# Will this change to a Trainium2 kernel pass its check?

The kernel runs 3 model parts in a row (fnetl, yuan, dsdec) on the 8 cores of one Trainium2 chip. It is written with Tile and Bass and kept as a source tree under src/, which a build step joins into one file. The check builds it, runs it in the instruction-level simulator with the race detector on, and compares the outputs with a reference. The source before the change passes.

## The change

~~~diff
--- a/src/dsdec/stage_cache.py
+++ b/src/dsdec/stage_cache.py
@@ -3,7 +3,8 @@
 from src.common.layout import cols
 from src.dsdec.config import KC, TILES
 ALU, BF = mybir.AluOpType, mybir.dt.bfloat16
-def turn_tiles(kit, banks, jobs):
+FED_AFTER = 4
+def turn_tiles(kit, banks, jobs, **fed):
     nc, a, pe = kit.nc, kit.arena, kit.pe
     left = []
     for n, (dst, tiles, rows) in enumerate(jobs):
@@ -17,6 +18,8 @@
         line, engine = (kit.dve, nc.vector) if n % 2 else (kit.act, nc.scalar)
         copy = nc.vector.tensor_copy if n % 2 else nc.scalar.copy
         pe.hold(engine, pe.tick(ins))
+        if fed and n == FED_AFTER:
+            kit.stream.feed(**fed, after=(pe, pe.n))
         left.append((line, line.tick(copy(dst, out))))
 def turn(kit, b, banks):
     a, pe, act, dve = kit.arena, kit.pe, kit.act, kit.dve
@@ -37,7 +40,7 @@
         m3, cos = a["M3"][:64, 0:64], a["TURN3"][:64, 0:1]
         dve.tick(nc.vector.scalar_tensor_tensor(m3, a["CB"][:64, IDENT : IDENT + 64], cos, a["M3"][:64, 64:128], ALU.mult, ALU.add))
         jobs = [(a["WUKT"][:, h, :], [a["WUK"][:, k, 128 * h : 128 * h + 128] for k in range(KC)], 128) for h in range(2)]
-        turn_tiles(kit, range(7), jobs + sequence_jobs(kit, b))
+        turn_tiles(kit, range(7), jobs + sequence_jobs(kit, b), until="WU3:1")
         s.last()
         s.ends(pe, *a.get("WUK", "CB", f"LAT{b}", f"ROT{b}"))
         s.ends(act, *a.get("WUKT", f"LATT{b}", f"ROTT{b}"))
--- a/src/fnetl/stage_ffn.py
+++ b/src/fnetl/stage_ffn.py
@@ -70,6 +70,9 @@
         s.ends(dve, *a.get("TABF", "CB"))
         nc.scalar.preload_act_table(GELU)
         kit.stream.feed(until="CSN", after=(pe, 2))
+        pe.hold(nc.gpsimd, 2)
+        pool.chain()
+        pool.tick(nc.gpsimd.nop())
         dve.hold(nc.tensor, bias_done)
         filled = up(kit, ODD, (0, 1, 2, 3))
         down(kit, s, ODD, (4, 5, 6, 7, 0, 1, 2, 3), filled)
--- a/src/schedule.py
+++ b/src/schedule.py
@@ -42,8 +42,11 @@
     stage_rows.partial(kit)
     exchange.send(to_partner(lambda rank: a["PS"][:, 1 - rank % 2], a["PX"][:]))
     stage_rows.run(kit)
-    exchange.send(*halves(kit, "X1B"))
-    stage_ffn.odd(kit)
+    with exchange.over(*a.get("IN0", "IN1")):
+        odd, even = halves(kit, "X1B")
+        exchange.send(odd)
+        stage_ffn.odd(kit)
+        exchange.send(even)
     with exchange.over(*a.get("SUM0", "GZ", "RATEZ", "SUME")):
         exchange.send(scatter(a["OUT0"][:], a["SUM0"][:]))
         stage_ffn.even_up(kit)
@@ -55,15 +58,21 @@
 def yuan(kit):
     a, exchange, send = kit.arena, kit.exchange, kit.exchange.send
     with exchange.over(*a.get("SUM0", "SUM1", "IN0", "IN1", "RATE")):
+        sums, inputs = [list(parts) for parts in (scatter_parts(kit), halves(kit, "H2T"))]
         stage_attention.run(kit)
-        send(*scatter_parts(kit))
+        exchange.start(sums[0])
+        exchange.arrive(block=True)
+        exchange.start(sums[1])
+        exchange.arrive()
         stage_norm.even(kit)
-        yuan_norm.run(kit)
-        exchange.start(*halves(kit, "H2T"), gather(a["LNR"][:, 80:120], a["RATE"][:]))
+        yuan_norm.first(kit)
+        exchange.start(inputs[0])
         stage_norm.even_scaled(kit)
         stage_cache.turn(kit, 2, (4, 7, 5, 6))
         stage_norm.rows(kit, 3)
-        exchange.arrive(1, block=True)
+        yuan_norm.second(kit)
+        exchange.start(inputs[1], gather(a["LNR"][:, 80:120], a["RATE"][:]))
+        exchange.arrive(1)
         yuan_ffn.first(kit)
         exchange.arrive()
     send(rows_to_root(kit, 0, a["Y0R"][:80, :], lambda rows: rows))
--- a/src/yuan/stage_ffn.py
+++ b/src/yuan/stage_ffn.py
@@ -24,9 +24,10 @@
 def first(kit):
     pe = kit.pe
     with kit.section("yuan_ffn_first") as s:
-        kit.pool.hold(kit.nc.sync, kit.pool.tick(kit.nc.gpsimd.nop()))
         for m in range(4):
             ins = products(kit, m, 0, 1)
+            if m == 0:
+                pe.hold(kit.nc.sync, pe.tick(ins))
         pe.hold(kit.nc.gpsimd, pe.tick(ins))
         kit.pool.tick(kit.nc.gpsimd.nop())
         s.last()
@@ -61,7 +62,6 @@
         s.ends(act, a["GT"])
         s.ends(dve, *a.get("GT", "RATE"))
         s.ends(pe, *a.get("IN0", "IN1", "GATE0", "UP0", "GATE1", "UP1"))
-        kit.stream.feed(until="WU3:1", after=(pe, full))
         nc.scalar.preload_act_table_set(norm.TABLES)
         def product(blocks, outs):
             for m, out in zip(blocks, outs):
--- a/src/yuan/stage_norm.py
+++ b/src/yuan/stage_norm.py
@@ -3,29 +3,35 @@
 from src.common.constants import LAST, vec
 from src.yuan.config import D, KZ, LATE, ROWS
 ACTF, ALU = mybir.ActivationFunctionType, mybir.AluOpType
-def run(kit):
+TOTAL = 2
+def half(kit, s, part):
+    nc, a, pe, act, dve = kit.nc, kit.arena, kit.pe, kit.act, kit.dve
+    fold.start(kit, part, a["ZR"][:])
+    full, m = fold.receive(kit, s, f"SUM{part}", part), slice(KZ * part, KZ * part + KZ)
+    bank = a.bank(part, 320).rearrange("p (m t) -> p m t", m=KZ)
+    pe.hold(nc.vector, full)
+    scaled = dve.tick(nc.vector.tensor_tensor(a[f"H2T{part}"][:], bank, norm.along(vec(kit, "yuan_g_m", KZ * part, KZ), ROWS), ALU.mult))
+    s.ends(dve, a[f"H2T{part}"])
+    dve.hold(nc.scalar, scaled)
+    squared = act.tick(nc.scalar.activation(a["SQ2"][:, m, :], bank, ACTF.Square))
+    act.hold(nc.vector, squared)
+    dve.tick(nc.vector.tensor_copy(a["X2"][:, m, :], bank))
+    act.hold(nc.tensor, squared)
+    return norm.column_sum(kit, a.bank(TOTAL, ROWS), a["SQ2"][:, m, :], first=part == 0, last=part == 1)
+def first(kit):
+    a, pe, act, dve = kit.arena, kit.pe, kit.act, kit.dve
+    with kit.section("yuan_norm_first") as s:
+        pe.tick(half(kit, s, 0))
+        s.last()
+        s.ends(pe, *a.get("ZR", "SQ2", "ONES_B", "CB"))
+        s.ends(act, a["SQ2"])
+        s.ends(dve, *a.get("X2", "VECB"))
+        s.ends_all(pe, act, dve)
+def second(kit):
     nc, a, pe, act, dve = kit.nc, kit.arena, kit.pe, kit.act, kit.dve
     with kit.section("yuan_norm") as s:
-        z, total = a["ZR"][:], a.bank(2, ROWS)
-        for part in range(2):
-            fold.start(kit, part, z)
-        full, scaled = [fold.receive(kit, s, f"SUM{part}", part) for part in range(2)], []
-        banks = [a.bank(part, 320).rearrange("p (m t) -> p m t", m=KZ) for part in range(2)]
-        for part, bank in enumerate(banks):
-            pe.hold(nc.vector, full[part])
-            gain = norm.along(vec(kit, "yuan_g_m", KZ * part, KZ), ROWS)
-            scaled.append(dve.tick(nc.vector.tensor_tensor(a[f"H2T{part}"][:], bank, gain, ALU.mult)))
-            s.ends(dve, a[f"H2T{part}"])
-        for part, bank in enumerate(banks):
-            m = slice(KZ * part, KZ * part + KZ)
-            dve.hold(nc.scalar, scaled[part])
-            squared = act.tick(nc.scalar.activation(a["SQ2"][:, m, :], bank, ACTF.Square))
-            act.hold(nc.vector, squared)
-            dve.tick(nc.vector.tensor_copy(a["X2"][:, m, :], bank))
-            act.hold(nc.tensor, squared)
-            ins = norm.column_sum(kit, total, a["SQ2"][:, m, :], first=part == 0, last=part == 1)
-        pe.hold(nc.scalar, pe.tick(ins))
-        norm.inverse_rms(kit, total, ROWS, D)
+        pe.hold(nc.scalar, pe.tick(half(kit, s, 1)))
+        norm.inverse_rms(kit, a.bank(TOTAL, ROWS), ROWS, D)
         s.ends(act, a["LNR"])
         nc.scalar.preload_act_table(ACTF.Silu)
         dve.chain()
~~~

## Review

The change splits exchanges in src/schedule.py, moves a stream feed into turn_tiles and halves yuan_norm. What do the schedule lines show about the order of sections and exchanges around these places?

~~~text
$ cat -n src/schedule.py | sed -n '1,80p'
1	from src.common.exchange import gather, scatter, scatter_rows, scatter_tokens, to_partner, to_root
2	from src.common.kit import Kit
3	from src.dsdec import config as dsdec_config
4	from src.dsdec import loads as dsdec_loads
5	from src.dsdec import stage_attend, stage_cache, stage_out, stage_queries
6	from src.dsdec import stage_ffn as dsdec_ffn
7	from src.dsdec import stage_finish as dsdec_finish
8	from src.fnetl import config as fnetl_config
9	from src.fnetl import loads as fnetl_loads
10	from src.fnetl import stage_ffn, stage_norm, stage_rows
11	from src.yuan import config as yuan_config
12	from src.yuan import loads as yuan_loads
13	from src.yuan import prepare, stage_attention, stage_finish
14	from src.yuan import stage_ffn as yuan_ffn
15	from src.yuan import stage_norm as yuan_norm
16	def spec():
17	    return {**fnetl_config.SPEC, **yuan_config.SPEC, **dsdec_config.SPEC}
18	def flat(t):
19	    return t[:].rearrange("p m t -> p (m t)")
20	def run(tc, ins, outs):
21	    kit = Kit(tc, ins, outs)
22	    kit.stream.plan(
23	        fnetl_loads.plan(kit), yuan_loads.plan(kit), yuan_loads.gate_up(kit, 0)[2:], dsdec_loads.sequence(kit, 2),
24	        yuan_loads.gate_up(kit, 1), yuan_loads.down(kit), dsdec_loads.first(kit), dsdec_loads.rest(kit),
25	    )
26	    fnetl(kit)
27	    yuan(kit)
28	    dsdec(kit)
29	    assert not kit.stream.pending, kit.stream.pending[0].key
30	def halves(kit, name):
31	    return (gather(flat(kit.arena[f"{name}{part}"]), kit.arena[f"IN{part}"][:]) for part in range(2))
32	def scatter_parts(kit):
33	    return (scatter(kit.arena[f"OUT{part}"][:], kit.arena[f"SUM{part}"][:]) for part in range(2))
34	def rows_to_root(kit, i, src, each):
35	    rows = kit.rows[i][:, :]
36	    return to_root(src, rows, lambda r: each(rows[r * rows.shape[0] // 8 : (r + 1) * rows.shape[0] // 8, :]))
37	def store(kit, engine, i):
38	    for _ in kit.exchange.on_root([engine.engine]):
39	        engine.dma_start(kit.outs[i][:, :], kit.rows[i][:, :])
40	def fnetl(kit):
41	    a, exchange = kit.arena, kit.exchange
42	    stage_rows.partial(kit)
43	    exchange.send(to_partner(lambda rank: a["PS"][:, 1 - rank % 2], a["PX"][:]))
44	    stage_rows.run(kit)
45	    exchange.send(*halves(kit, "X1B"))
46	    stage_ffn.odd(kit)
47	    with exchange.over(*a.get("SUM0", "GZ", "RATEZ", "SUME")):
48	        exchange.send(scatter(a["OUT0"][:], a["SUM0"][:]))
49	        stage_ffn.even_up(kit)
50	        prepare.turn_angles(kit, (2, 3))
51	        stage_norm.run(kit)
52	        exchange.send(gather(flat(a["ZR"]), a["GZ"][:]), gather(a["LNZ"][:, 40:80], a["RATEZ"][:]))
53	        stage_ffn.even_down(kit)
54	        exchange.send(scatter(a["OUT1"][:], a["SUME"][:]))
55	def yuan(kit):
56	    a, exchange, send = kit.arena, kit.exchange, kit.exchange.send
57	    with exchange.over(*a.get("SUM0", "SUM1", "IN0", "IN1", "RATE")):
58	        stage_attention.run(kit)
59	        send(*scatter_parts(kit))
60	        stage_norm.even(kit)
61	        yuan_norm.run(kit)
62	        exchange.start(*halves(kit, "H2T"), gather(a["LNR"][:, 80:120], a["RATE"][:]))
63	        stage_norm.even_scaled(kit)
64	        stage_cache.turn(kit, 2, (4, 7, 5, 6))
65	        stage_norm.rows(kit, 3)
66	        exchange.arrive(1, block=True)
67	        yuan_ffn.first(kit)
68	        exchange.arrive()
69	    send(rows_to_root(kit, 0, a["Y0R"][:80, :], lambda rows: rows))
70	    store(kit, kit.nc.gpsimd, 0)
71	    yuan_ffn.run(kit, dsdec_loads.keys(kit))
72	    last_rows = [gather(flat(a[f"P24{part}"]), a[f"GX{part}"][:]) for part in range(2)]
73	    rows = [scatter(a[f"OUT{part}"][:], a[f"IN{part}"][:]) for part in range(2)]
74	    send(*(x for pair in zip(last_rows, rows) for x in pair))
75	def dsdec(kit):
76	    nc, a, send = kit.nc, kit.arena, kit.exchange.send
77	    stage_cache.run(kit, 0)
78	    stage_queries.first(kit)
79	    stage_queries.run(kit)
80	    send(scatter_tokens(a["QS"][:], a["GQ"][:]))
~~~

The change relies on kit.exchange, kit.stream.feed and the counter lines. Which files under src define exchange, stream, feed, hold, tick and arrive?

~~~text
$ grep -rnE 'def (over|send|start|arrive|feed|hold|tick|chain|section|ends|ends_all|last|receive|halves|scatter|scatter_parts|gather|bank|get|column_sum|inverse_rms)\b' src
src/schedule.py:30:def halves(kit, name):
src/schedule.py:32:def scatter_parts(kit):
src/common/norm.py:4:def over(ap, blocks):
src/common/norm.py:8:def column_sum(kit, total, src, *, first=True, last=True):
src/common/norm.py:13:def inverse_rms(kit, total, tokens, width, rows=128, place=None):
src/common/section.py:13:    def ends(self, line, *tensors):
src/common/section.py:15:    def ends_all(self, *lines):
src/common/section.py:20:    def last(self):
src/common/kit.py:19:    def section(self, name):
src/common/arena.py:28:    def get(self, *names):
src/common/arena.py:30:    def bank(self, i, cols, *, rows=128, at=0, dtype=mybir.dt.float32):
src/common/lines.py:6:    def tick(self, instruction):
src/common/lines.py:10:    def hold(self, engine, count=None):
src/common/lines.py:12:    def chain(self):
src/common/stream.py:22:    def feed(self, size=None, *, until=None, after=None):
src/common/stream.py:37:    def start(self, load):
src/common/stream.py:54:    def hold(self, engine, *keys):
src/common/fold.py:4:def start(kit, bank, residual):
src/common/fold.py:7:def receive(kit, s, place, bank, *, first=False, cols=slice(0, 320), last=True):
src/common/exchange.py:16:def gather(src, dst):
src/common/exchange.py:18:def scatter(src, dst):
src/common/exchange.py:32:    def over(self, *outs, rooted=False):
src/common/exchange.py:39:    def send(self, *parts):
src/common/exchange.py:49:    def start(self, *parts):
src/common/exchange.py:55:    def arrive(self, count=None, *, block=False):
~~~

The schedule shows stage order; the definitions of over, send, start, arrive, feed, hold and tick lie in src/common. The diff makes exchange.start and arrive run in smaller groups. How does src/common/exchange.py count arrivals, order its rounds and close an over block?

~~~text
$ cat -n src/common/exchange.py | sed -n '1,80p'
1	from contextlib import contextmanager
2	from typing import NamedTuple
3	from concourse import bass, mybir
4	from concourse.libnrt import PhysicalAddress, get_dma_mask_from_physical, logical_to_physical_core_id
5	CORES = [list(range(8))]
6	ARMS = 128
7	class Part(NamedTuple):
8	    src: object
9	    dst: object
10	    form: dict
11	    slot: object = None
12	    own: bool = True
13	    pair: bool = False
14	    def direct(self):
15	        return self.pair or self.slot is not None
16	def gather(src, dst):
17	    return Part(src, dst, dict(repeat="R p f -> S p R f"))
18	def scatter(src, dst):
19	    return Part(src, dst, dict(rearrange="R p S f -> S p R f"))
20	def scatter_tokens(src, dst):
21	    return Part(src, dst, dict(rearrange="R (S b) c -> S (b R) c"))
22	def scatter_rows(src, dst):
23	    return Part(src, dst, dict(rearrange="R (S h) c -> S R h c"))
24	def to_root(src, dst, slot, own=True):
25	    return Part(src, dst, {}, slot, own)
26	def to_partner(src, dst):
27	    return Part(src, dst, {}, pair=True)
28	class Exchange:
29	    def __init__(self, tc):
30	        self.tc, self.opened, self.sems, self.under_way = tc, None, [], []
31	    @contextmanager
32	    def over(self, *outs, rooted=False):
33	        outs = [out if isinstance(out, bass.AP) else out[:] for out in outs]
34	        with self.tc.collective(replica_groups=CORES, shared_outs=outs, sems=len(outs), alternate_barrier_sems=rooted) as cc:
35	            self.opened, self.sems = cc, list(cc.sems)
36	            yield
37	            assert not self.sems and not self.under_way, f"{len(self.sems)} sends are missing"
38	            self.opened = None
39	    def send(self, *parts):
40	        direct = [part for part in parts if part.direct()]
41	        if not self.opened:
42	            with self.over(*(part.dst for part in parts), rooted=len(direct) == len(parts)):
43	                return self.send(*parts)
44	        self.start(*(part for part in parts if not part.direct()))
45	        self.arrive(block=bool(direct))
46	        if direct:
47	            self._point_to_point([(part, self.sems.pop(0)) for part in direct])
48	        self.tc.no_sync_barrier()
49	    def start(self, *parts):
50	        for part in parts:
51	            arrived = self.sems.pop(0)
52	            step = self.opened.remote_dma_broadcast_einops(part.dst, part.src, remote_sem=arrived, **part.form)
53	            self.under_way.append((part.dst, arrived, step))
54	        self.tc.no_sync_barrier()
55	    def arrive(self, count=None, *, block=False):
56	        now, self.under_way = self.under_way[:count], self.under_way[count:] if count else []
57	        for dst, arrived, step in now:
58	            self.opened.wait_inc(arrived, step, acquire=[dst], block_collective=block)
59	    def _point_to_point(self, parts):
60	        cc = self.opened
61	        for arm in self.tc.SwitchCoreId([mybir.EngineType.Pool], n=ARMS):
62	            rank = rank_of(arm)
63	            for part, arrived in parts:
64	                to = core_of(arm, rank ^ 1 if part.pair else 0)
65	                if part.pair or rank or part.own:
66	                    src, dst = (part.src(rank), part.dst) if part.pair else (part.src, part.slot(rank))
67	                    engines = get_dma_mask_from_physical(int(arm), to.phys)
68	                    cc.remote_dma(dst, src, remote_sem=arrived, pid=to.pnc, routing_id=to.rid, dma_engine_mask=engines)
69	            for part, arrived in parts:
70	                senders = [rank ^ 1] if part.pair else [] if rank else range(0 if part.own else 1, 8)
71	                if senders:
72	                    masks = [get_dma_mask_from_physical(core_of(arm, r).phys, int(arm)) for r in senders]
73	                    cc.wait_inc(arrived, sum(mask.bit_count() for mask in masks), acquire=[part.dst])
74	    def on_root(self, engines):
75	        for arm in self.tc.SwitchCoreId(engines, n=ARMS):
76	            if rank_of(arm) == 0:
77	                yield arm
78	def rank_of(arm):
79	    return arm.logical % 8
80	def core_of(arm, rank):
~~~

The definitions list places get and bank in src/common/arena.py. How does the arena place tensors in memory and what does a bank map to?

~~~text
$ cat -n src/common/arena.py | sed -n '1,80p'
1	from concourse import mybir
2	from src.common.plan import PLACES, REGIONS
3	BANK = 512
4	SIZE = {mybir.dt.bfloat16: 2, mybir.dt.float32: 4}
5	class Arena:
6	    def __init__(self, nc):
7	        self.nc, self.placed = nc, {}
8	        total = sum(REGIONS.values())
9	        nc.alloc_sbuf_tensor("arena", [128, total], mybir.dt.uint8, align_bytes=64)
10	        base = nc.sbuf_base - total
11	        self.start = {}
12	        for name, size in REGIONS.items():
13	            self.start[name] = base
14	            base += size
15	        self.touched = set()
16	        self.used = set()
17	        self.banks = [nc.alloc_psum_tensor(f"bank{i}", [128, BANK], mybir.dt.float32) for i in range(8)]
18	    def __getitem__(self, name):
19	        self.used.add(name)
20	        if name not in self.placed:
21	            region, offset, shape, dtype = PLACES[name]
22	            size = SIZE[dtype]
23	            for n in shape[1:]:
24	                size *= n
25	            assert offset + size <= REGIONS[region], (name, offset + size, REGIONS[region])
26	            self.placed[name] = self.nc.alloc_sbuf_tensor_at(name, list(shape), dtype, offset=self.start[region] + offset)
27	        return self.placed[name]
28	    def get(self, *names):
29	        return [self[name] for name in names]
30	    def bank(self, i, cols, *, rows=128, at=0, dtype=mybir.dt.float32):
31	        self.touched.add(i)
32	        whole = self.banks[i][:]
33	        return (whole if dtype == mybir.dt.float32 else whole.bitcast(dtype))[:rows, at : at + cols]
~~~

The feed to WU3:1 moves from yuan_ffn.run into turn_tiles. What guarded the old feed in src/yuan/stage_ffn.py?

~~~text
$ cat -n src/yuan/stage_ffn.py | sed -n '1,80p'
1	from concourse import mybir
2	from src.common import evacuate, norm
3	from src.common.layout import cols
4	from src.yuan.config import FT, KD, LATE, ROWS, T
5	SILU, MULT = mybir.ActivationFunctionType.Silu, mybir.AluOpType.mult
6	BANKS = ((0, 1), (2, 3), (4, 5), (6, 7))
7	SHORT = FT[-1][1]
8	def outputs(kit, m):
9	    count, up_from = FT[m][1], 64 if FT[m][1] <= 64 else 0
10	    gate, up = (kit.arena.bank(bank, T) for bank in BANKS[m % 4])
11	    return gate[:count, :], up[up_from : up_from + count, :]
12	def products(kit, m, *quarters):
13	    a, (first, count), per = kit.arena, FT[m], KD // 4
14	    for quarter in quarters:
15	        half, at = quarter // 2, per * (quarter % 2)
16	        got = a[f"IN{half}"][:].rearrange("p r (k t) -> p r k t", k=KD // 2)
17	        for k in range(at, at + per):
18	            for out, name in zip(outputs(kit, m), ("GATE", "UP")):
19	                ins = kit.nc.tensor.matmul(
20	                    out, a[f"{name}{half}"][:, k, first : first + count], got[:, :, k, :],
21	                    start=quarter == 0 and k == 0, stop=quarter == 3 and k == at + per - 1,
22	                )
23	    return ins
24	def first(kit):
25	    pe = kit.pe
26	    with kit.section("yuan_ffn_first") as s:
27	        kit.pool.hold(kit.nc.sync, kit.pool.tick(kit.nc.gpsimd.nop()))
28	        for m in range(4):
29	            ins = products(kit, m, 0, 1)
30	        pe.hold(kit.nc.gpsimd, pe.tick(ins))
31	        kit.pool.tick(kit.nc.gpsimd.nop())
32	        s.last()
33	        s.ends(pe, *kit.arena.get("IN0", "GATE0", "UP0"))
34	        s.ends_all(pe)
35	def run(kit, aside):
36	    nc, a, pe, act, dve = kit.nc, kit.arena, kit.pe, kit.act, kit.dve
37	    with kit.section("yuan_ffn") as s:
38	        made = []
39	        kit.stream.aside(nc.scalar, aside, 0)
40	        kit.stream.feed(until="GCR")
41	        kit.stream.hold(nc.tensor, "GATE1:0", "UP1:0")
42	        for m in range(4):
43	            products(kit, m, 2)
44	        kit.stream.hold(nc.tensor, "GATE1:1", "UP1:1")
45	        for m, (_, count) in enumerate(FT):
46	            if m >= 4:
47	                dve.hold(nc.tensor, made[m - 4])
48	                products(kit, m, 0, 1, 2)
49	            full = pe.tick(products(kit, m, 3))
50	            (gate, up), scaled, gated = outputs(kit, m), a["GT"][:count, m % 2], a["SG"][:count, m % 2, :]
51	            pe.hold(nc.vector, full)
52	            rate = a["RATE"][:count].rearrange("p r t -> p (r t)")
53	            over = dve.tick(nc.vector.tensor_tensor(scaled[:, 0, :], gate, rate, MULT))
54	            dve.tick(nc.vector.tensor_tensor(scaled[:, 1, :], up, rate, MULT))
55	            dve.hold(nc.scalar, over)
56	            act.hold(nc.vector, act.tick(nc.scalar.activation(gated, scaled[:, 0, :], SILU)))
57	            dve.chain()
58	            if m == len(FT) - 1:
59	                nc.vector.tensor_tensor(a["HID"][64 : 64 + count, m, :], gated, scaled[:, 1, :], MULT)
60	            made.append(dve.tick(nc.vector.tensor_tensor(a["HID"][:count, m, :], gated, scaled[:, 1, :], MULT)))
61	        s.ends(act, a["GT"])
62	        s.ends(dve, *a.get("GT", "RATE"))
63	        s.ends(pe, *a.get("IN0", "IN1", "GATE0", "UP0", "GATE1", "UP1"))
64	        kit.stream.feed(until="WU3:1", after=(pe, full))
65	        nc.scalar.preload_act_table_set(norm.TABLES)
66	        def product(blocks, outs):
67	            for m, out in zip(blocks, outs):
68	                for k in range(len(FT) - 1):
69	                    if m == 0:
70	                        dve.hold(nc.tensor, made[k])
71	                    nc.tensor.matmul(out, a["WDN"][:, k, cols(m)], a["HID"][:, k, :], start=k == 0, stop=False)
72	            if blocks[0] == 0:
73	                dve.hold(nc.tensor, made[-1])
74	            return [
75	                nc.tensor.matmul(out, a["WDN"][half, len(FT) - 1, cols(m)], a["HID"][half, len(FT) - 1, :], start=False, stop=True)
76	                for half, m, out in zip((slice(0, SHORT), slice(64, 64 + SHORT)), blocks, outs)
77	            ]
78	        def last_rows(part):
79	            act.hold(nc.vector)
80	            dve.chain()
~~~

turn_tiles gets the fed argument and stage_cache.run passes until WU3:1. What do the sections in src/dsdec/stage_cache.py do, and which tensors and banks are in use at the feed?

~~~text
$ cat -n src/dsdec/stage_cache.py | sed -n '1,70p'
1	from concourse import mybir
2	from src.common.constants import IDENT, TURN_D
3	from src.common.layout import cols
4	from src.dsdec.config import KC, TILES
5	ALU, BF = mybir.AluOpType, mybir.dt.bfloat16
6	def turn_tiles(kit, banks, jobs):
7	    nc, a, pe = kit.nc, kit.arena, kit.pe
8	    left = []
9	    for n, (dst, tiles, rows) in enumerate(jobs):
10	        if n >= len(banks):
11	            line, count = left[n - len(banks)]
12	            line.hold(nc.tensor, count)
13	        width = 128 * len(tiles)
14	        out = a.bank(banks[n % len(banks)], width, rows=rows, dtype=BF)
15	        for j, tile in enumerate(tiles):
16	            ins = nc.tensor.transpose(out[:, 128 * j : 128 * j + 128], tile, a["CB"][:, :128])
17	        line, engine = (kit.dve, nc.vector) if n % 2 else (kit.act, nc.scalar)
18	        copy = nc.vector.tensor_copy if n % 2 else nc.scalar.copy
19	        pe.hold(engine, pe.tick(ins))
20	        left.append((line, line.tick(copy(dst, out))))
21	def turn(kit, b, banks):
22	    a, pe, act, dve = kit.arena, kit.pe, kit.act, kit.dve
23	    with kit.section(f"dsdec_turn{b}") as s:
24	        turn_tiles(kit, banks, sequence_jobs(kit, b))
25	        s.last()
26	        s.ends(pe, *a.get(f"LAT{b}", f"ROT{b}", "CB"))
27	        s.ends(act, *a.get(f"LATT{b}", f"ROTT{b}"))
28	        s.ends(dve, *a.get(f"LATT{b}", f"ROTT{b}"))
29	        s.ends_all(pe, act, dve)
30	def run(kit, b):
31	    nc, a, pe, act, dve = kit.nc, kit.arena, kit.pe, kit.act, kit.dve
32	    with kit.section("dsdec_prepare") as s:
33	        nc.vector.memset(a["QP"][:], 0.0)
34	        turn = nc.vector.tensor_scalar_mul(a["M3"][:64, 64:128], a["CB"][:64, TURN_D : TURN_D + 64], a["TURN3"][:64, 1:2])
35	        dve.tick(turn)
36	        dve.chain()
37	        m3, cos = a["M3"][:64, 0:64], a["TURN3"][:64, 0:1]
38	        dve.tick(nc.vector.scalar_tensor_tensor(m3, a["CB"][:64, IDENT : IDENT + 64], cos, a["M3"][:64, 64:128], ALU.mult, ALU.add))
39	        jobs = [(a["WUKT"][:, h, :], [a["WUK"][:, k, 128 * h : 128 * h + 128] for k in range(KC)], 128) for h in range(2)]
40	        turn_tiles(kit, range(7), jobs + sequence_jobs(kit, b))
41	        s.last()
42	        s.ends(pe, *a.get("WUK", "CB", f"LAT{b}", f"ROT{b}"))
43	        s.ends(act, *a.get("WUKT", f"LATT{b}", f"ROTT{b}"))
44	        s.ends(dve, *a.get("WUKT", "QP", "M3", "TURN3", f"LATT{b}", f"ROTT{b}"))
45	        s.ends_all(pe, act, dve)
46	def sequence_jobs(kit, b):
47	    a, jobs = kit.arena, []
48	    for k in range(KC):
49	        tiles = [a[f"LAT{b}"][:, t, cols(k)] for t in range(TILES)]
50	        jobs.append((a[f"LATT{b}"][:, k, :], tiles, 128))
51	    return jobs + [(a[f"ROTT{b}"][:64, :], [a[f"ROT{b}"][:, t, :] for t in range(TILES)], 64)]
~~~

The change adds a hold on gpsimd and a pool tick in the odd section. What does src/fnetl/stage_ffn.py do around the feed to CSN and the pool counts?

~~~text
$ cat -n src/fnetl/stage_ffn.py | sed -n '1,80p'
1	from concourse import mybir
2	from src.common import constants, evacuate, norm
3	from src.common.constants import vec
4	from src.common.layout import cols
5	from src.fnetl.config import EVEN, HALF, KD, KF, ODD, ROWS, part_of
6	from src.yuan.prepare import FoldHalves
7	GELU, ALU = mybir.ActivationFunctionType.Gelu_apprx_tanh, mybir.AluOpType
8	ALL = 8 * HALF
9	BIAS_BANK = 7
10	EVEN_BANKS, AHEAD = (5, 6, 7, 0, 1, 2, 3, 4), 6
11	def residual(kit):
12	    nc, a, dve, pool = kit.nc, kit.arena, kit.dve, kit.pool
13	    both = a["STAT"][:, 0:KD]
14	    dve.hold(nc.gpsimd, dve.tick(nc.vector.tensor_tensor(both, vec(kit, "fnetl_b_a0"), vec(kit, "fnetl_b_m0down"), ALU.add)))
15	    for part in (ODD, EVEN):
16	        x, rate = a["X1R"][:, part], part_of(a["LNR"][:, 80 : 80 + ROWS], part)
17	        pool.tick(nc.gpsimd.tensor_tensor(x, part_of(a["CV"][:], part), norm.over(rate, KD), ALU.mult))
18	        pool.chain()
19	        pool.tick(nc.gpsimd.tensor_tensor(x, x, norm.along(both, HALF), ALU.add))
20	def bias_of(kit):
21	    return kit.arena["STAT"][:, KD : KD + KF]
22	def hidden_bias(kit):
23	    nc, a, pe, dve = kit.nc, kit.arena, kit.pe, kit.dve
24	    column, sums = vec(kit, "fnetl_b_a0"), a.bank(BIAS_BANK, KF)
25	    for m in range(KF):
26	        for k in range(KD):
27	            ins = nc.tensor.matmul(sums[:, m : m + 1], a["WU1"][:, k, cols(m)], column[:, k : k + 1], start=k == 0, stop=k == KD - 1)
28	    pe.hold(nc.vector, pe.tick(ins))
29	    return dve.tick(nc.vector.tensor_tensor(bias_of(kit), sums, vec(kit, "fnetl_b_m0up"), ALU.add))
30	def up(kit, part, banks, meanwhile=None):
31	    nc, a, pe, act = kit.nc, kit.arena, kit.pe, kit.act
32	    got, out = a[f"IN{part}"][:].rearrange("p r (k t) -> p r k t", k=KD), a["H1"][:, :, ALL * part : ALL * part + ALL]
33	    filled = []
34	    for m in range(KF):
35	        for k in range(KD):
36	            ins = nc.tensor.matmul(a.bank(banks[m], ALL), a["WU1"][:, k, cols(m)], got[:, :, k, :], start=k == 0, stop=k == KD - 1)
37	            if m == k == 0:
38	                pe.tick(ins)
39	        full = pe.tick(ins)
40	        if meanwhile:
41	            meanwhile(m)
42	        pe.hold(nc.scalar, full)
43	        filled.append(act.tick(nc.scalar.activation(out[:, m, :], a.bank(banks[m], ALL), GELU, bias=bias_of(kit)[:, m : m + 1])))
44	    return filled
45	def down_products(kit, part, blocks, outs, filled=None):
46	    nc, a = kit.nc, kit.arena
47	    hidden = a["H1"][:, :, ALL * part : ALL * part + ALL]
48	    for i, ks in enumerate((range(KF // 2), range(KF // 2, KF))):
49	        done = []
50	        if filled and blocks[0] == 0:
51	            kit.stream.hold(nc.tensor, f"WD1:{i}")
52	        for m, out in zip(blocks, outs):
53	            for k in ks:
54	                if filled and m == 0:
55	                    kit.act.hold(nc.tensor, filled[k])
56	                ins = nc.tensor.matmul(out, a["WD1"][:, k, cols(m)], hidden[:, k, :], start=k == 0, stop=k == KF - 1)
57	            done.append(ins)
58	    return done
59	def down(kit, s, part, banks, filled=None, made=0, meanwhile=None):
60	    def product(blocks, outs):
61	        return down_products(kit, part, blocks, outs, filled)
62	    evacuate.by_receiver(kit, s, KD, banks, product, per_part=KD, tokens=HALF, part=part, made=made, after_pair=meanwhile)
63	def odd(kit):
64	    nc, a, pe, act, dve, pool = kit.nc, kit.arena, kit.pe, kit.act, kit.dve, kit.pool
65	    with kit.section("fnetl_ffn") as s:
66	        residual(kit)
67	        s.ends(pool, a["X1R"])
68	        bias_done = hidden_bias(kit)
69	        constants.cast_tables_rest(kit)
70	        s.ends(dve, *a.get("TABF", "CB"))
71	        nc.scalar.preload_act_table(GELU)
72	        kit.stream.feed(until="CSN", after=(pe, 2))
73	        dve.hold(nc.tensor, bias_done)
74	        filled = up(kit, ODD, (0, 1, 2, 3))
75	        down(kit, s, ODD, (4, 5, 6, 7, 0, 1, 2, 3), filled)
76	        s.ends_all(pe, act, dve)
77	        s.last()
78	        s.ends(pool, *a.get("CV", "STAT", "LNR"))
79	        s.ends(pe, *a.get("IN0", "H1", "WU1", "WD1", "VECB"))
80	        s.ends(act, *a.get("H1", "STAT"))
~~~

The arena maps names to fixed offsets from src/common/plan.py. The change alters lifetimes of IN0, IN1, H2T, SUM, ZR, RATE and WU3. Candidate hazards: X1B1 overwritten in odd before its late gather, WU3 loads over live LAT0 bytes, PSUM bank 2 across sections, semaphore order. At which offsets do the plan lines place these tensors?

~~~text
$ cat -n src/common/plan.py | sed -n '41,119p'
41	    "X": ("A", 0, (128, 5, 512), bf),
42	    "CD": ("A", 5120, (128, 4, 1024), bf),
43	    "SD": ("A", 13312, (128, 4, 1024), bf),
44	    "CT": ("A", 21504, (80, 2, 2, 640), bf),
45	    "X1R": ("C", 0, (128, 2, 8, 40), f32),
46	    "CTT": ("A", 26624, (128, 5, 320), bf),
47	    "PT": ("A", 29824, (128, 4, 2, 160), bf),
48	    "XH": ("A", 32384, (80, 2, 512), bf),
49	    "PS": ("A", 34432, (128, 2, 8, 80), bf),
50	    "PX": ("W8", 0, (128, 8, 80), bf),
51	    "TABF": ("C", 8768, (128, 316), f32),
52	    "VECR": ("C", 10816, (128, 128), bf),
53	    "CSN": ("C", 11584, (80, 2, 4, 64), bf),
54	    "Y0R": ("W11", 2048, (128, 1024), bf),
55	    "H1": ("C", 12800, (128, 4, 640), bf),
56	    "WU1": ("D", 0, (128, 8, 512), bf),
57	    "WD1": ("D", 8192, (128, 4, 1024), bf),
58	    "FOLD": ("H", 0, (128, 4, 256), bf),
59	    "VS": ("W1", 0, (128, 8, 80), f32),
60	    "CV": ("W2", 0, (128, 8, 80), f32),
61	    "SQ": ("W2", 2560, (128, 8, 80), bf),
62	    "X1B0": ("W2", 3840, (128, 8, 40), bf),
63	    "X1B1": ("W2", 4480, (128, 8, 40), bf),
64	    "VB": ("W7", 0, (128, 8, 80), bf),
65	    "Y0T": ("W8", 0, (128, 8, 80), bf),
66	    "SUME": ("C", 17920, (128, 8, 320), bf),
67	    "CVE": ("C", 7680, (128, 8, 40), f32),
68	    "SQE": ("C", 8960, (128, 8, 40), bf),
69	    "VBE": ("C", 9600, (128, 8, 40), bf),
70	    "VSE": ("C", 10240, (128, 8, 40), f32),
71	    "SUM0": ("H", 2048, (128, 8, 320), bf),
72	    "SUM1": ("H", 7168, (128, 8, 320), bf),
73	    "OUT0": ("OUT", 0, (128, 8, 320), bf),
74	    "OUT1": ("OUT", 5120, (128, 8, 320), bf),
75	    "IN0": ("IN", 0, (128, 8, 320), bf),
76	    "IN1": ("IN", 5120, (128, 8, 320), bf),
77	    "GATE0": ("A", 0, (128, 8, 688), bf),
78	    "UP0": ("A", 11008, (128, 8, 688), bf),
79	    "GATE1": ("A", 22016, (128, 8, 688), bf),
80	    "UP1": ("A", 33024, (128, 8, 688), bf),
81	    "WQ": ("B", 0, (128, 16, 256), bf),
82	    "WK": ("B", 8192, (128, 16, 256), bf),
83	    "WV": ("B", 16384, (128, 16, 256), bf),
84	    "WO": ("B", 24576, (128, 2, 2048), bf),
85	    "WDN": ("C", 0, (128, 6, 2048), bf),
86	    "ZR": ("W12", 0, (128, 8, 40), bf),
87	    "LNZ": ("K", 4960, (128, 80), f32),
88	    "RATEZ": ("W9", 0, (128, 8, 40), f32),
89	    "CRS": ("W1", 0, (128, 2, 320), f32),
90	    "GZ": ("C", 2560, (128, 8, 320), bf),
91	    "GZC": ("C", 7680, (128, 8, 320), bf),
92	    "PTT": ("D", 0, (128, 2, 3, 320), bf),
93	    "V": ("D", 3840, (128, 3, 256), bf),
94	    "P": ("D", 5376, (128, 2, 3, 320), bf),
95	    "QK": ("D", 9216, (128, 4, 320), bf),
96	    "AB0": ("D", 11776, (128, 2, 2, 320), bf),
97	    "AB1": ("W6", 0, (128, 2, 2, 320), bf),
98	    "MIX": ("D", 14336, (128, 2, 320), bf),
99	    "X2": ("W1", 0, (128, 16, 40), f32),
100	    "GT": ("W2", 0, (128, 2, 2, 320), bf),
101	    "RATE": ("W7", 0, (128, 8, 40), f32),
102	    "SQ2": ("W2", 2560, (128, 16, 40), bf),
103	    "H2T0": ("W2", 3840, (128, 8, 40), bf),
104	    "H2T1": ("W2", 4480, (128, 8, 40), bf),
105	    "HID": ("W6", 0, (128, 6, 320), bf),
106	    "SG": ("W9", 0, (128, 2, 320), bf),
107	    "Y1T": ("W8", 0, (128, 8, 40, 2), bf),
108	    "Y1R": ("W11", 0, (80, 1024), bf),
109	    "XM": ("W11", 0, (128, 16, 24), bf),
110	    "P240": ("W7", 0, (128, 8, 24), bf),
111	    "P241": ("W7", 384, (128, 8, 24), bf),
112	    "WG3": ("A", 0, (128, 16, 684), bf),
113	    "WU3": ("A", 21888, (128, 16, 684), bf),
114	    "LATT0": ("B", 0, (128, 4, 1024), bf),
115	    "LATT1": ("B", 8192, (128, 4, 1024), bf),
116	    "LATT2": ("B", 16384, (128, 4, 1024), bf),
117	    "ROTT0": ("B", 24576, (128, 1024), bf),
118	    "ROTT1": ("B", 26624, (128, 1024), bf),
119	    "ROTT2": ("B", 28672, (128, 1024), bf),
~~~

The plan file runs past the part read so far. Which places do the last lines give, including those of the dsdec stage such as LAT0 and WUK?

~~~text
$ cat -n src/common/plan.py | sed -n '120,169p'
120	    "WQ3": ("D", 0, (128, 16, 384), bf),
121	    "WKV": ("W14", 0, (128, 16, 72), bf),
122	    "LAT0": ("F", 0, (128, 8, 512), bf),
123	    "LAT1": ("F", 8192, (128, 8, 512), bf),
124	    "LAT2": ("F", 16384, (128, 8, 512), bf),
125	    "ROT0": ("F", 24576, (128, 8, 64), bf),
126	    "ROT1": ("F", 25600, (128, 8, 64), bf),
127	    "ROT2": ("F", 26624, (128, 8, 64), bf),
128	    "WUK": ("H", 0, (128, 4, 256), bf),
129	    "WUV": ("H", 2048, (128, 4, 256), bf),
130	    "WUKT": ("B", 30720, (128, 2, 512), bf),
131	    "WO3": ("H", 4096, (128, 2, 2048), bf),
132	    "GX0": ("W2", 0, (128, 8, 192), bf),
133	    "GX1": ("W2", 3072, (128, 8, 192), bf),
134	    "X3T": ("W12", 0, (128, 16, 24), bf),
135	    "GO0": ("OUT", 0, (128, 8, 192), bf),
136	    "GO1": ("OUT", 3072, (128, 8, 192), bf),
137	    "SQQ": ("W9", 0, (128, 16, 24), bf),
138	    "HQ0": ("W9", 768, (128, 8, 24), bf),
139	    "HQ1": ("W9", 1152, (128, 8, 24), bf),
140	    "X4": ("W1", 0, (128, 16, 24), f32),
141	    "DR": ("W2", 0, (128, 576), f32),
142	    "SQ3": ("W2", 2560, (128, 16, 24), bf),
143	    "H3T": ("W2", 3840, (128, 16, 24), bf),
144	    "PR": ("W6", 0, (128, 1040), bf),
145	    "PRT": ("W6", 2080, (128, 9, 96), bf),
146	    "CTX": ("W6", 3808, (128, 512), bf),
147	    "OS0": ("W7", 0, (128, 8, 24), bf),
148	    "OS1": ("W7", 384, (128, 8, 24), bf),
149	    "Y2T": ("W8", 0, (128, 8, 24, 2), bf),
150	    "SG3": ("W9", 0, (128, 6, 24), bf),
151	    "GT3": ("W2", 0, (128, 2, 6, 24), f32),
152	    "FR0": ("F", 0, (128, 8, 192), bf),
153	    "FR1": ("F", 3072, (128, 8, 192), bf),
154	    "FS0": ("W9", 576, (128, 8, 24), bf),
155	    "FS1": ("W9", 960, (128, 8, 24), bf),
156	    "HID3": ("W9", 1344, (128, 6, 24), bf),
157	    "Y2R0": ("W11", 0, (48, 512), bf),
158	    "Y2R1": ("W11", 2048, (48, 512), bf),
159	    "QS": ("OUT", 0, (24, 1224), bf),
160	    "GQ": ("OUT", 2464, (24, 1224), bf),
161	    "KT": ("W13", 0, (128, 3), bf),
162	    "GC": ("OUT", 6144, (24, 2, 512), bf),
163	    "GCT": ("W13", 1152, (128, 2, 4, 24), bf),
164	    "QB": ("W13", 1536, (128, 4, 24), bf),
165	    "MX3": ("W13", 1728, (128, 2, 24), bf),
166	    "LNT": ("W13", 1824, (128, 5, 3), bf),
167	    "PD": ("W13", 1856, (128, 3), bf),
168	    "LNB": ("W13", 64, (3, 512), bf),
169	}
~~~

The schedule imports src/dsdec/loads.py for the load lists. Which loads lie between GCR and WU3:1, in which order, and which tensors do they target?

~~~text
$ cat -n src/dsdec/loads.py | sed -n '1,40p'
1	from src.common import layout
2	from src.common.stream import Load
3	from src.dsdec.config import HID, KC, TILES
4	def sequence(kit, b):
5	    a, ins = kit.arena, kit.ins
6	    whole = ins["dsdec_lat_past"][b].rearrange("(p t) c -> p t c", t=TILES)
7	    out = [Load(f"ROT{b}", a[f"ROT{b}"], a[f"ROT{b}"][:], ins["dsdec_rot_past"][b].rearrange("(p t) c -> p t c", t=TILES))]
8	    return out + [Load(f"LAT{b}", a[f"LAT{b}"], a[f"LAT{b}"][:, t : t + 4], whole[:, t : t + 4]) for t in (0, 4)]
9	def angles(kit):
10	    t, out = kit.arena["TURN3"], []
11	    for c, name in enumerate(("dsdec_cos", "dsdec_sin")):
12	        out += [Load("TURN3", t, t[32 * h : 32 * h + 32, c : c + 1], kit.ins[name][:, :].rearrange("o e -> e o")) for h in range(2)]
13	    return out
14	def latent(kit, place, name):
15	    return Load(place, kit.arena[place], kit.arena[place][:], kit.ins[name][:, :, :].rearrange("(k p) h e -> p k (h e)", k=KC))
16	def keys(kit):
17	    return layout.load(kit, "WKV", "dsdec_w_kv")
18	def first(kit):
19	    a, ins, out = kit.arena, kit.ins, []
20	    out += sequence(kit, 0) + angles(kit) + [latent(kit, "WUK", "dsdec_w_uk")] + sequence(kit, 1)
21	    out += layout.load(kit, "WQ3", "dsdec_w_q")
22	    return out + [latent(kit, "WUV", "dsdec_w_uv"), Load("GCR", a["GCR"], a["GCR"][:, :], ins["dsdec_g_c"][:].unsqueeze(0).to_broadcast([3, 512]))]
23	def rest(kit):
24	    a, ins = kit.arena, kit.ins
25	    out = layout.paired(layout.load(kit, "WG3", "dsdec_w_gate", 4), layout.load(kit, "WU3", "dsdec_w_up", 4))
26	    src = ins["dsdec_w_o"]
27	    out[4:4] = [Load("WO3", a["WO3"], a["WO3"][:, h, :], src[128 * h : 128 * h + 128, :]) for h in range(2)]
28	    wd, src = a["WDN"], ins["dsdec_w_down"]
29	    out += [Load(f"WD3:{k // 3}", wd, wd[:, k, :], src[128 * k : 128 * k + 128, :]) for k in range(5)]
30	    return out + [Load("WD3:1", wd, wd[: HID - 640, 5, :], src[640:HID, :])]
~~~

The load list puts WG3 and WU3 alone behind GCR up to WU3:1, likely before WO3; both lie in region A, apart from F, H and B. Bank 2 now carries the partial total over a section boundary. Which start and stop flags does column_sum in src/common/norm.py set, and which tensors does inverse_rms touch?

~~~text
$ cat -n src/common/norm.py | sed -n '1,60p'
1	from concourse import mybir
2	ACTF, ALU = mybir.ActivationFunctionType, mybir.AluOpType
3	TABLES = "natural_log_exp_and_others"
4	def over(ap, blocks):
5	    return ap.unsqueeze(1).to_broadcast([ap.shape[0], blocks, ap.shape[1]])
6	def along(ap, tokens):
7	    return ap.unsqueeze(2).to_broadcast([ap.shape[0], ap.shape[1], tokens])
8	def column_sum(kit, total, src, *, first=True, last=True):
9	    blocks = src.shape[1]
10	    for m in range(blocks):
11	        ins = kit.nc.tensor.matmul(total, kit.arena["ONES_B"][:], src[:, m, :], start=first and m == 0, stop=last and m == blocks - 1)
12	    return ins
13	def inverse_rms(kit, total, tokens, width, rows=128, place=None):
14	    nc, act, lnr = kit.nc, kit.act, place or kit.arena["LNR"]
15	    second = lnr.shape[1] // 2
16	    log, rate = lnr[:rows, :tokens], lnr[:rows, second : second + tokens]
17	    act.tick(nc.scalar.activation(log, total, ACTF.Ln, bias=kit.arena["EPS"][:rows], scale=1.0 / width))
18	    act.chain()
19	    return act.tick(nc.scalar.activation(rate, log, ACTF.Exp, scale=-0.5)), rate
20	def centered(kit, full, banks, sums, gain, *, tokens, width=1024, places=("VB", "VS", "CV", "SQ"), rates=None, meanwhile=None):
21	    nc, a, pe, act, dve = kit.nc, kit.arena, kit.pe, kit.act, kit.dve
22	    vb, vs, cv, sq = a.get(*places)
23	    half = lambda t, h: t[:, 4 * h : 4 * h + 4, :tokens]
24	    def out(line, copy, to, h):
25	        step = 4 // len(banks[h])
26	        for i, bank in enumerate(banks[h]):
27	            at = 4 * h + step * i
28	            ins = copy(to[:, at : at + step, :tokens], bank.rearrange("p (m t) -> p m t", m=step))
29	        return line.tick(ins)
30	    pe.hold(nc.scalar, full[0])
31	    low = out(act, nc.scalar.copy, vb, 0)
32	    moved = out(act, nc.scalar.copy, vs, 0)
33	    pe.hold(nc.vector, full[1])
34	    high = out(dve, nc.vector.tensor_copy, vb, 1)
35	    out(dve, nc.vector.tensor_copy, vs, 1)
36	    act.hold(nc.tensor, low)
37	    column_sum(kit, sums[0], half(vb, 0), last=False)
38	    dve.hold(nc.tensor, high)
39	    pe.hold(nc.vector, pe.tick(column_sum(kit, sums[0], half(vb, 1), first=False)))
40	    act.hold(nc.vector, moved)
41	    dve.chain()
42	    for h in range(2):
43	        minus = nc.vector.scalar_tensor_tensor(half(cv, h), over(sums[0], 4), -1.0 / width, half(vs, h), ALU.mult, ALU.add)
44	        dve.hold(nc.scalar, dve.tick(minus))
45	        act.hold(nc.tensor, act.tick(nc.scalar.activation(half(sq, h), half(cv, h), ACTF.Square)))
46	        ins = column_sum(kit, sums[1], half(sq, h), first=h == 0, last=h == 1)
47	    pe.hold(nc.scalar, pe.tick(ins))
48	    if meanwhile:
49	        meanwhile()
50	    for h in range(2):
51	        act.hold(nc.vector, act.n - 1 + h)
52	        dve.tick(nc.vector.tensor_tensor(half(cv, h), half(cv, h), along(gain[:, 4 * h : 4 * h + 4], tokens), ALU.mult))
53	    return inverse_rms(kit, sums[1], tokens, width, place=rates)
~~~

The odd section calls evacuate.by_receiver, and the pool hold adds a wait before its later pool ticks. Which lines of src/common/evacuate.py use pool, OUT or other tensors?

~~~text
$ grep -rnE . src/common/evacuate.py
1:from src.common import fold
2:def by_receiver(kit, s, blocks, banks, product, *, per_part, tokens, part=0, made=0, after_pair=None, after_part=None):
3:    nc, a, pe = kit.nc, kit.arena, kit.pe
4:    left = []
5:    for first in range(0, blocks, 2):
6:        pair, outs = (first, first + 1), []
7:        for m in pair:
8:            if m >= len(banks):
9:                line, count = left[m - len(banks)]
10:                line.hold(nc.tensor, count)
11:            outs.append(a.bank(banks[m % len(banks)], 8 * tokens))
12:        full = [pe.tick(ins) for ins in product(pair, outs)] if first >= made else [0, 0]
13:        for m, out, count in zip(pair, outs, full):
14:            line, engine = (kit.dve, nc.vector) if m % 2 else (kit.act, nc.scalar)
15:            copy = nc.vector.tensor_copy if m % 2 else nc.scalar.copy
16:            if count:
17:                pe.hold(engine, count)
18:            to = fold.part_view(kit, part + m // per_part, per_part)
19:            left.append((line, line.tick(copy(to[:, :, m % per_part, :], out.rearrange("p (s t) -> p s t", s=8)))))
20:        if after_pair:
21:            after_pair(first)
22:        if first % per_part == per_part - 2:
23:            whole = part + first // per_part
24:            s.ends(kit.act, a[f"OUT{whole}"])
25:            s.ends(kit.dve, a[f"OUT{whole}"])
26:            if after_part:
27:                after_part(whole)
~~~

column_sum and evacuate showed no pool use in odd and flags that start the total only in part 0. The LATT0 shape has four blocks, so seven jobs follow when KC is 4, and index 4 exists. The question that remains is whether the check passes with the split exchanges, the split norm and the later feed.

## Verdict

1. The change sends X1B1 after odd, splits the yuan exchanges and norm by half, and moves the WG3/WU3 feed into dsdec_prepare.
2. X1B1 holds W2 bytes 4480 to 5120. In odd, CV holds W2 bytes 0 to 2560 and is read; evacuate writes OUT, so the source survives.
3. The Pool wait in odd needs PE tick 2, the first IN0 product. The odd half is sent ahead of the section behind no_sync_barrier, so no core needs a peer's later send. No cycle was found.
4. Pool's wait for SUM0 precedes the SUM1 send, which uses another slot; peers send SUM0 without needing SUM1. This weighs most and likely does not deadlock.
5. Slots pop in the order SUM0, SUM1, IN0, IN1, RATE; arrive(1) takes IN0 after its own send.
6. Bank 2 carries the partial sum: column_sum starts it in part 0 and stops it in part 1. The turn uses banks 4, 7, 5, 6 and rows uses bank 3. SQ2 ends at W2 byte 3840, where H2T0 begins.
7. The feed targets region A; prepare reads LAT0, ROT0 in F and WUK in H. GATE and UP ended in yuan_ffn. WUK and LAT0 precede GCR, so they are fed earlier.
8. The SP wait in yuan_ffn_first needs GATE0 and UP0. The plan of yuan_loads and the collective's barrier code stay unread, so these are open but light.

Forecast: passes.

## The check

~~~text
tile_stack_fnetl_yuan_dsdec.py: 39 modules, 2088 lines
Relative error of output 0 in the simulator: 3.311e-03
Relative error of output 1 in the simulator: 6.543e-03
Relative error of output 2 in the simulator: 7.509e-03
1 passed
~~~

## What the pass rests on

The changed kernel passed. The partial sum in PSUM bank 2 lives across the turn and rows sections, which is new. How does the simulator in lib/concourse/bass_interp.py treat a matmul with start False into a bank that other products wrote since?

~~~text
$ grep -rnE 'accumulat|pending_zero|zero_region' lib/concourse/bass_interp.py
(library or docs, not printed)
~~~

What does the changed src/yuan/stage_norm.py look like around TOTAL?

~~~text
$ cat -n src/yuan/stage_norm.py | sed -n '1,45p'
1	from concourse import mybir
2	from src.common import fold, norm
3	from src.common.constants import LAST, vec
4	from src.yuan.config import D, KZ, LATE, ROWS
5	ACTF, ALU = mybir.ActivationFunctionType, mybir.AluOpType
6	TOTAL = 2
7	def half(kit, s, part):
8	    nc, a, pe, act, dve = kit.nc, kit.arena, kit.pe, kit.act, kit.dve
9	    fold.start(kit, part, a["ZR"][:])
10	    full, m = fold.receive(kit, s, f"SUM{part}", part), slice(KZ * part, KZ * part + KZ)
11	    bank = a.bank(part, 320).rearrange("p (m t) -> p m t", m=KZ)
12	    pe.hold(nc.vector, full)
13	    scaled = dve.tick(nc.vector.tensor_tensor(a[f"H2T{part}"][:], bank, norm.along(vec(kit, "yuan_g_m", KZ * part, KZ), ROWS), ALU.mult))
14	    s.ends(dve, a[f"H2T{part}"])
15	    dve.hold(nc.scalar, scaled)
16	    squared = act.tick(nc.scalar.activation(a["SQ2"][:, m, :], bank, ACTF.Square))
17	    act.hold(nc.vector, squared)
18	    dve.tick(nc.vector.tensor_copy(a["X2"][:, m, :], bank))
19	    act.hold(nc.tensor, squared)
20	    return norm.column_sum(kit, a.bank(TOTAL, ROWS), a["SQ2"][:, m, :], first=part == 0, last=part == 1)
21	def first(kit):
22	    a, pe, act, dve = kit.arena, kit.pe, kit.act, kit.dve
23	    with kit.section("yuan_norm_first") as s:
24	        pe.tick(half(kit, s, 0))
25	        s.last()
26	        s.ends(pe, *a.get("ZR", "SQ2", "ONES_B", "CB"))
27	        s.ends(act, a["SQ2"])
28	        s.ends(dve, *a.get("X2", "VECB"))
29	        s.ends_all(pe, act, dve)
30	def second(kit):
31	    nc, a, pe, act, dve = kit.nc, kit.arena, kit.pe, kit.act, kit.dve
32	    with kit.section("yuan_norm") as s:
33	        pe.hold(nc.scalar, pe.tick(half(kit, s, 1)))
34	        norm.inverse_rms(kit, a.bank(TOTAL, ROWS), ROWS, D)
35	        s.ends(act, a["LNR"])
36	        nc.scalar.preload_act_table(ACTF.Silu)
37	        dve.chain()
38	        dve.tick(nc.vector.tensor_scalar_mul(a["XM"][:], a["X2"][:, :, LATE:], a["MASKS"][:, LAST : LAST + 1]))
39	        s.last()
40	        s.ends(pe, *a.get("ZR", "SQ2", "ONES_B", "CB"))
41	        s.ends(act, *a.get("SQ2", "EPS"))
42	        s.ends(dve, *a.get("XM", "MASKS", "X2", "VECB"))
43	        s.ends_all(pe, act, dve)
~~~

The grep in lib/concourse/bass_interp.py matched one line on an unrelated list, so how a matmul with start False is modelled stays unread. The stage_norm lines show TOTAL set once, in line 6, and column_sum starting the total only for part 0. Does a total in bank 7, which the turn between the halves also uses, make the check fail, and at which outputs?

Bank 2 holds the first half of the sum of squares from yuan_norm_first until yuan_norm adds the second half. The turn between them gets banks 4, 7, 5 and 6, and rows gets bank 3, so neither touches bank 2. With TOTAL = 7, transpose job 1 of the turn should overwrite the partial sum. The second half should be added to latent bits, and the rate of the yuan norm should be wrong on every core.

~~~diff
--- a/src/yuan/stage_norm.py
+++ b/src/yuan/stage_norm.py
@@ -3,7 +3,7 @@
 from src.common.constants import LAST, vec
 from src.yuan.config import D, KZ, LATE, ROWS
 ACTF, ALU = mybir.ActivationFunctionType, mybir.AluOpType
-TOTAL = 2
+TOTAL = 7
 def half(kit, s, part):
     nc, a, pe, act, dve = kit.nc, kit.arena, kit.pe, kit.act, kit.dve
     fold.start(kit, part, a["ZR"][:])
~~~

Likely wrong values: the build and the race detector should accept the kernel, output 0 should keep its error of 3.311e-03, and outputs 1 and likely 2 should exceed the tolerance because the yuan rate would lack the first half of the sum.

~~~text
tile_stack_fnetl_yuan_dsdec.py: 39 modules, 2088 lines
E   concourse.bass_interp.WorkerFailure: Worker process crashed during simulation: 1 (exit code 1), 2 (exit code 1), 3 (exit code 1), 4 (exit code 1), 5 (exit code 1), 6 (exit code 1), 7 (exit code 1), 8 (exit code 1)
E   Worker 1 raised RuntimeError: I-1733: a transpose of 1- or 2-byte elements into bank7 clears the has_written bits of its PSUM bank on partitions 0-127 while an accumulation group is still open there (no stop=True yet): that group's next start=False matmul would overwrite its partial sums instead of accumulating
E   caused by RuntimeError: in instruction I-1733: OpDebugInfo(OpDebugInfoData { op_name: None, tensorizer_id: None, filename: Some("tile_stack_fnetl_yuan_dsdec.py"), lineno: Some(734), bass_funcname: Some("dsdec_stage_cache__turn_tiles"), kernel_name: Some("test_tile_stack_fnetl_yuan_dsdec:timed_kernel"), 
E   (The other workers' errors are in this exception's `raised`, and on stderr.)
1 failed
~~~

## Why

In src/yuan/stage_norm.py the changed kernel opens the sum of squares in PSUM bank 2 in yuan_norm_first and closes it in yuan_norm; between them the turn uses banks 4, 7, 5 and 6, and rows uses bank 3. It passed; with TOTAL = 7 worker 1 stopped at a transpose into bank7 in turn_tiles. The runs do not isolate the split exchanges, the late X1B1 send or the moved feed.

The try slipped in expecting the second half to be added to latent bits: by the message, the transpose clears the has_written bits of its bank while the group is open, and the simulator raises there.

For the yuan total, the versions that passed put no turn transpose into its bank while its group was open, and the version that did failed.

Read before the verdict: src/schedule.py:1-80, src/common/exchange.py:1-80, src/common/arena.py:1-80, src/yuan/stage_ffn.py:1-80, src/dsdec/stage_cache.py:1-70, src/fnetl/stage_ffn.py:1-80, src/common/plan.py:41-119, src/common/plan.py:120-169, src/dsdec/loads.py:1-40, src/common/norm.py:1-60.
